# Will this change to a Trainium2 kernel pass its check?

The kernel runs 3 model parts in a row (gemma, jetmoe, whisper) on the 8 cores of one Trainium2 chip. It is written with Tile and Bass and kept as a source tree under src/, which a build step joins into one file. The check builds it, runs it in the instruction-level simulator with the race detector on, and compares the outputs with a reference. The source before the change passes.

## The change

~~~diff
--- a/src/common/plan.py
+++ b/src/common/plan.py
@@ -34,7 +34,8 @@
     "remote": (0, 32768),
     "first": (32768, 57344),
     "memT": (90112, 15360),
-    "late": (106496, 28672),
+    "late": (106496, 20480),
+    "late2": (135168, 8064),
     "wide": (143232, 15744),
     "work": (180608, 22080),
     "x": (208128, 2560),
--- a/src/whisper/cross_query.py
+++ b/src/whisper/cross_query.py
@@ -6,7 +6,7 @@
 from src.whisper.fold import Fold
 def fold_cq(k):
     k.fold_cq = Fold(k, "cq", k.work_tile, [k.w_cq], k.b_cq)
-    k.fold_cq.products(0, k.lnB[:, :, 0:2], "cq_rows")
+    k.fold_cq.products(0, k.lnB[:], "cq_rows")
     k.fold_cq.split()
 def spread_cq(k):
     k.fold_cq.spread("cq_gb")
--- a/src/whisper/fold.py
+++ b/src/whisper/fold.py
@@ -3,20 +3,27 @@
 from src.common.matmul import accumulate
 from src.common.norms import rsqrt_by_log, shared_moments, variance
 from src.whisper.config import CW, EPS, NK, T
+ROWS = 32
+TILES = 4
 class Fold:
     def __init__(self, k, name, tile, weights, bias):
         self.k, self.name, self.tile, self.weights, self.bias = k, name, tile, weights, bias
         self.width = CW * len(weights)
     def products(self, i, gains, role):
+        nc, cols = self.k.nc, ts(i, CW)
         if i == 0:
-            self.ps = self.k.bank(role, [2, self.width])
-        pairs = [(gains[:, a, :], self.weights[i][:, a, :]) for a in range(NK)]
-        pairs.append((self.k.second[:], self.bias[:, ts(i, CW)]))
-        self.k.last = accumulate(self.k.nc, self.ps[:, ts(i, CW)], pairs)
+            self.ps = self.k.bank(role, [TILES * ROWS, self.width])
+        for a in range(NK):
+            n = a % TILES
+            self.k.last = nc.tensor.matmul(
+                self.ps[ts(n, ROWS), cols], gains[:, a, :], self.weights[i][:, a, :], start=a < TILES,
+                stop=n > 0 and a + TILES >= NK,
+            )
+        nc.tensor.matmul(self.ps[0:ROWS, cols], self.k.second[:], self.bias[:, cols], start=False, stop=True)
     def split(self):
-        rows = self.tile(self.name + "_rows", [2, self.width], F32)
+        rows = self.tile(self.name + "_rows", [TILES * ROWS, self.width], F32)
         copy(self.k.nc, "vector", rows[:], self.ps[:])
-        self.terms = self.tile(self.name + "_terms", [2, 2, self.width])
+        self.terms = self.tile(self.name + "_terms", [TILES * ROWS, 2, self.width])
         split_in_two(self.k.nc, self.terms[:, 0, :], self.terms[:, 1, :], rows[:])
     def spread(self, role):
         k = self.k
--- a/src/whisper/loads.py
+++ b/src/whisper/loads.py
@@ -1,5 +1,6 @@
 import concourse.bass as bass
 from src.common.base import P, ts
+from src.common.ordering import look_back
 from src.common.stream import in_steps, row, runs, tiles_of, whole
 from src.whisper.config import CW, D, LAST, LATE_IN_FLIGHT, NC, NF, NK, NM, UP
 def vectors(k):
@@ -36,24 +37,27 @@
     k.stream.load("whisper_x", [*first, *w_qkv])
     k.stream.load("whisper_rows", rest)
     k.k_loads = [mem[0], *halves(k.w_ck, wck)]
-    k.next_loads = [*mem[1:6], *w_o, w_cq, *halves(k.w_cv, wcv)]
+    k.next_loads = [*mem[1:6], *w_o]
+    k.v_loads = [w_cq, *halves(k.w_cv, wcv)]
 def load_k(k, after):
     k.stream.load("whisper_k", k.k_loads, after=after)
-def load_next(k, after):
-    k.stream.load("whisper_next", k.next_loads, after=after)
-def load_late(k, after):
+def load_next(k):
+    look_back(k.nc, [k.X0, k.ST0])
+    k.stream.load("whisper_next", k.next_loads)
+def load_v(k, behind):
+    look_back(k.nc, behind)
+    k.stream.load("whisper_v", k.v_loads)
+def load_late(k, behind):
     ins = k.ins
-    k.space.lay(k, "late", w_up=[P, NK, UP], w_down=(NM, [P, D]))
+    look_back(k.nc, behind)
+    k.space.lay(k, "late", w_up=[P, NK, UP], w_down=(LAST, [P, D]))
+    k.w_down += [k.tile("late2", f"w_down{m}", [P, D]) for m in range(LAST, NM)]
     wco = ins["w_co"][:, :].rearrange("(i r) c -> r i c", r=320)
     wup = runs(ins["w_up"], NK)
     wdown = ins["w_down"][:, :].rearrange("(p m) c -> p m c", m=NM)
-    wd = [whole(w, wdown[:, m]) for m, w in enumerate(k.w_down)]
-    k.last_loads = wd[LAST:]
     loads = [
         ([k.w_coO], [(k.w_coO[:, 0::2], wco[0:128]), (k.w_coO[:, 1::2], wco[192:320])]), whole(k.w_coC, wco[128:192]),
-        in_steps(k.w_up, wup, 2), *wd[:LAST],
+        in_steps(k.w_up, wup, 2), *(whole(w, wdown[:, m]) for m, w in enumerate(k.w_down)),
     ]
-    k.stream.load("whisper_late", loads, after=after, flight=LATE_IN_FLIGHT)
-def load_last(k, after):
-    k.stream.load("whisper_last", k.last_loads, after=after)
+    k.stream.load("whisper_late", loads, flight=LATE_IN_FLIGHT)
 
--- a/src/whisper/mlp.py
+++ b/src/whisper/mlp.py
@@ -10,7 +10,7 @@
         k.upgb_ps = k.bank("up_gb", [P, NM, 2])
     for m in ms:
         pairs = [(k.w_up[:, a, m::NM], k.lnB[:, a, 2:4]) for a in range(NK)]
-        accumulate(nc, k.upgb_ps[:, m, :], [*pairs, (k.b_up[:, m::NM], k.second[:])])
+        accumulate(nc, k.upgb_ps[:, m, :], [*pairs, (k.b_up[:, m::NM], k.second[:, 0:2])])
     if ms[-1] == NM - 1:
         k.upGB = k.tile("work", "upGB", [P, NM, 2], F32)
         copy(nc, "scalar", k.upGB[:], k.upgb_ps[:])
@@ -20,7 +20,7 @@
     turn(nc, [pt[:, m, :] for m in range(2)], [k.x2f[:, m, :] for m in range(2)], k.const.ident32)
     k.res3 = k.tile("work", "res3", [T, CW], F32)
     nc.vector.tensor_copy(k.res3[:].rearrange("t (q m) -> t m q", m=2), pt[:])
-def mlp(k):
+def mlp(k, beside):
     nc = k.nc
     ups = [k.bank("up", [P, T], turn=m) for m in range(NM)]
     dn = [k.bank("down", [P, n, T], turn=b) for b, n in enumerate((5, 3, 2))]
@@ -37,7 +37,8 @@
     def spread_copy(c):
         copy(nc, "scalar", bc[:, c, :], bc_ps[c][:])
     def up(m):
-        accumulate(nc, ups[m][:], [(k.w_up[:, a, m::NM], k.X2[:, a, :]) for a in range(NK)])
+        last = accumulate(nc, ups[m][:], [(k.w_up[:, a, m::NM], k.X2[:, a, :]) for a in range(NK)])
+        k.mark.setdefault("up", last)
     def center(m):
         nc.vector.scalar_tensor_tensor(
             out=pre[:, m, :], in0=bc[:, 0, :], scalar=k.upGB[:, m, 0:1], in1=ups[m][:], op0=ALU.mult,
@@ -57,6 +58,7 @@
     var = variance(nc, st, EPS)
     rstd = k.tile("work", "ln3_rstd", [T, 1], F32)[:]
     rsqrt_by_power(nc, rstd, var, k.const)
+    beside()
     rest_of_mean()
     spread(0)
     up(2)
--- a/src/whisper/order.py
+++ b/src/whisper/order.py
@@ -13,7 +13,8 @@
 from src.whisper.cross_query import (
     cross_q, cross_q_products, cross_q_tiles, cross_qc_tile, fold_cq, spread_cq, swap_cq,
 )
-from src.whisper.loads import load_input, load_k, load_last, load_late, load_next, own_gain
+from src.whisper.fold import ROWS
+from src.whisper.loads import load_input, load_k, load_late, load_next, load_v, own_gain
 from src.whisper.mlp import exchange_partials, final_residual, fold_up, gather_output, mlp, reduce_columns
 from src.whisper.plan import input_tiles, remote_tiles
 from src.whisper.again import take_again
@@ -46,7 +47,7 @@
 def take_input(k, exchange, summands, announce):
     x = input_columns(k, exchange, summands, announce)
     run(x, 1)
-    k.lnA, out = feature_columns(k, k.rowsA, k.early_tile, "lnA", "columns")
+    k.lnA, out = feature_columns(k, k.rowsA, k.early_tile, "lnA", "columns", ROWS)
     out()
     run(x)
 def fold_input(k):
@@ -57,24 +58,23 @@
     for i in range(3):
         fold_qkv(k, i)
     k.fold_qkv.split()
-    others["turn0"]()
     others["cut2"]()
-    k.background.settle()
-    others["send_shared"]()
-    others["send0"]()
+    keep_warm(k, 4, 2)
+    load_next(k)
 def self_attention(k):
     run, others = k.background.run, k.others
     project_qkv(k, 0)
     project_qkv(k, 1)
-    load_next(k, k.mark["x"])
     spread_qkv(k)
     evacuate_qk(k)
     swap_c(k)
     project_qkv(k, 2)
-    self_transposes(k)
+    others["turn0"]()
     others["turn1"]()
     k.background.settle()
-    others["send1"]()
+    others["send_shared"]()
+    others["send0"]()
+    self_transposes(k)
     run("T00 T01")
     self_scores(k, 0)
     self_scores(k, 1)
@@ -100,8 +100,7 @@
     others["turn_rest"]()
     k.background.settle()
     others["open_root"]()
-    others["send2"]()
-    others["send_rest"]()
+    others["send1"]()
     more_constants(k)
 def self_output(k):
     run = k.background.run
@@ -110,7 +109,10 @@
     run("own T30 T31 T40 K30 K31 T41")
     k.background.settle()
     k.res1 = residual(k, k.xb, 4, 0, "res1")
+    load_v(k, [k.MO, k.MC])
     o_projection(k, lambda: run("K40"), lambda: run("norms"))
+    k.others["send2"]()
+    k.others["send_rest"]()
     run("T50 K41 M2 T51 v_bias K50 K51 M4")
     fold_cq(k)
 def value(k, f):
@@ -123,13 +125,12 @@
     swap_k(k, 0, 4)
     swap_k(k, 4, 6)
     others["done"]()
+    load_late(k, [k.X1, k.ST1])
     cross_q_products(k)
-    load_late(k, k.mark["cq"])
     spread_cq(k)
     cross_q(k)
     swap_cq(k)
     others["add0"]()
-    others["add1"]()
     cross_q_tiles(k)
     bg.settle()
     k.kv_banks[:] = KV_BANKS_BESIDE_SCORES
@@ -143,13 +144,10 @@
     run("V11")
     bg.settle()
     swap_v(k, 0, 2)
-    drip(k, 2)
     value(k, 2)
-    drip(k, 2)
     cross_softmax(k, 1)
     k.nc.scalar.preload_act_table_set("gelu_apprx_tanh_and_others")
     value(k, 3)
-    drip(k, 2)
     value(k, 4)
     cross_norm(k, 0)
     value(k, 5)
@@ -168,19 +166,18 @@
 def cross_output(k, stores):
     warm, others = partial(keep_warm, k), k.others
     fold_up(k, (0, 1, 2))
-    for name in ("add2", "add_ahead"):
+    for name in ("add1", "add2", "add_ahead"):
         others[name]()
     k.background.settle()
+    drip(k, 6)
     co_projection(k, lambda: warm(2, 3))
     fold_up(k, (3, 4))
-    load_last(k, k.mark["x2s"])
-    k.background.loads += stores(True)
-    k.background.load_rest(k.mark["x2s"])
-    drip(k, 4)
-    assert not k.drips
     final_residual(k)
     warm(4, 6)
-    mlp(k)
+    mlp(k, lambda: drip(k, 4))
+    assert not k.drips
+    k.background.loads += stores(True)
+    k.background.load_rest(k.mark["up"])
     exchange_partials(k)
     k.background.loads += stores(False)
     k.background.load_rest(k.mark["y3"])
--- a/src/whisper/vectors.py
+++ b/src/whisper/vectors.py
@@ -1,20 +1,27 @@
+from functools import partial
 import concourse.bass as bass
 from src.common.base import ALU, AX, F32, P
 from src.common.constants import diagonal, select, up_to_diagonal
 from src.common.evacuate import copy
 from src.common.matmul import make_zeros, spread_row
 from src.whisper.config import CW, NA, NB, NK, T, TC
+from src.whisper.fold import ROWS
+LNB_AT = 5120
 def constants(k):
     nc = k.nc
     make_zeros(k, "first")
     k.mask = k.tile("first", "mask", [T, T])
     up_to_diagonal(nc.gpsimd, k.mask[:])
-    k.second = k.tile("first", "second", [1, 2])
-    nc.vector.memset(k.second[:, 0:1], 0.0)
+    k.second = k.tile("first", "second", [1, ROWS])
+    nc.vector.memset(k.second[:], 0.0)
     nc.vector.memset(k.second[:, 1:2], 1.0)
-    k.row_of = k.tile("first", "row_of", [2, 2, T])
+    k.row_of = k.tile("first", "row_of", [P, 2, T])
+    ones = k.tile("first", "row_ones", [P, 2])
+    rows = k.const.ident[:].rearrange("p (n r) -> p r n", r=ROWS)
     for n in range(2):
-        nc.vector.tensor_copy(k.row_of[:, n, :], k.const.ident[0:2, n : n + 1].broadcast_to([2, T]))
+        with nc.allow_low_precision("sums of one 1 and zeros"):
+            nc.vector.tensor_reduce(out=ones[:, n : n + 1], in_=rows[:, n, :], axis=AX.X, op=ALU.add)
+        nc.vector.tensor_copy(k.row_of[:, n, :], ones[:, n : n + 1].to_broadcast([P, T]))
     k.space.lay(k, "first", QA=[P, 120], QB=[P, 120], QC=[P, 120])
     for t in (k.QA, k.QB, k.QC):
         nc.vector.memset(t[:], 0.0)
@@ -42,14 +49,16 @@
         diagonal(pool, cols)
         diagonal(pool, cols, n)
     diagonal(pool, k.tokC[:], 2 * NB)
-def feature_columns(k, rows, tile, name, bank):
+def feature_columns(k, rows, tile, name, bank, width=None):
     nc, n = k.nc, rows.shape[0]
     ps = k.bank(bank, [P, NK, n])
     for a in range(NK):
         last = nc.tensor.matmul(ps[:, a, :], lhsT=rows[:, a::NK], rhs=k.const.ident[:n, :n], start=True, stop=True)
     k.mark.setdefault("columns", last)
-    cols = tile(name, [P, NK, n])
-    return cols, lambda: copy(nc, "vector", cols[:], ps[:])
+    cols = tile(name, [P, NK, width or n])
+    if width:
+        nc.vector.memset(cols[:], 0.0)
+    return cols, lambda: copy(nc, "vector", cols[:, :, 0:n], ps[:])
 def own_columns(k, m):
     return bass.ds(k.col0 + m, CW // 2, 2)
 def vector_units(k, bank):
@@ -63,7 +72,7 @@
             nc.tensor.matmul(ps[lo : lo + 64, 2:3], lhsT=k.b_ck[:, 128:192], rhs=one, start=True, stop=True)
         return lambda: copy(nc, "vector", k.b_ckf[:], ps[:])
     def norms():
-        k.lnB, out = feature_columns(k, k.rowsB, k.work_tile, "lnB", bank())
+        k.lnB, out = feature_columns(k, k.rowsB, partial(k.tile, "late2", at=LNB_AT), "lnB", bank(), ROWS)
         return out
     def own():
         ps = k.bank(bank(), [80, 2, 7])
~~~

## Review

The diff shrinks region "late" in src/common/plan.py to 20480 bytes and adds "late2" at 135168 with 8064 bytes, which then holds w_down tiles and lnB at offset 5120. Starting from that hunk: which byte ranges do the regions of the plan cover, and does anything else name the bytes from 126976 to 143232?

~~~text
$ cat -n src/common/plan.py | sed -n '1,80p'
1	from src.common.arena import check_apart
2	CONST = (210688, 1568)
3	GEMMA = {
4	    "h2": (0, 18432),
5	    "hid0": (18432, 18432),
6	    "hid1": (36864, 18432),
7	    "hid2": (55296, 18432),
8	    "hid3": (73728, 18432),
9	    "wo": (92160, 9216),
10	    "wr": (101376, 9216),
11	    "w0": (110592, 24576),
12	    "w1": (135168, 24576),
13	    "w2": (159744, 24576),
14	    "keep": (184320, 26368),
15	}
16	GEMMA_Y = (162176, 18432)
17	JETMOE = {
18	    "ring": (0, 90112),
19	    "hs_all": (90112, 11264),
20	    "mine1": (105472, 1024),
21	    "mine0": (159744, 1536),
22	    "xT": (110592, 16384),
23	    "recv": (126976, 8192),
24	    "rows": (135168, 8064),
25	    "ws": (143232, 11264),
26	    "early": (154496, 5248),
27	    "x": (162176, 18432),
28	    "late": (180608, 3712),
29	    "keep": (184320, 23808),
30	}
31	DENSE = {"w": (0, 24576), "hid": (121856, 5120), "x": (65728, 16384)}
32	WHISPER_LOADED = [(32768, 32960), (86208, 3904)]
33	WHISPER = {
34	    "remote": (0, 32768),
35	    "first": (32768, 57344),
36	    "memT": (90112, 15360),
37	    "late": (106496, 28672),
38	    "wide": (143232, 15744),
39	    "work": (180608, 22080),
40	    "x": (208128, 2560),
41	    "gain": (212256, 32),
42	}
43	WHISPER_EARLY = {"early": (110592, 16384)}
44	GEMMA_BANKS = {
45	    "xT": (0, 1, 6), "rot": 7, "k": 2, "v": 3, "q": (4, 5),
46	    "scores": 6, "turned": 1, "mix": 7,
47	    "gain": (2, 3), "y": (2, 3), "row_y": 1, "row_x": 1, "sum_y": 0, "sum_x": 6, "x1T": 0, "r2": 6,
48	    "w_gate": (4, 2), "w_up": (5, 3),
49	    "w_gate_piped": (0, 2, 4), "w_up_piped": (1, 3, 5),
50	    "y2": (6, 5), "row_z": (0, 0, 0, 1), "sum_z": (7, 2, 7, 0),
51	}
52	DOWN_BANKS = ((0, 3), (3, 3), (6, 3), (9, 1), (10, 3), (13, 3))
53	CUT_BANKS = ({"vector": 0, "scalar": 1}, {"vector": 2, "scalar": 3}, {"vector": 4, "scalar": 5})
54	AHEAD_BANKS = ((6, "vector"), (7, "scalar"))
55	WHISPER_BANKS = {
56	    "columns": 0, "qkv_rows": 1, "qkv_gb": (0, 7), "x_own": 6,
57	    "qk": 6, "v": 7, "qk_turned": 5, "qkc_turned": 7,
58	    "self_scores": (6, 5, 7), "self_P": 6, "self_mix": 5,
59	    "project": (5, 6), "gram": 7,
60	    "memT": (0, 1),
61	    "cq_rows": 0, "cq_gb": 5, "cq": 7, "cq_turned": 7, "cqc": 5,
62	    "scores": (0, 3), "P": (0, 1, 3, 4), "norm": 0, "mix": 2, "mix_c": 5,
63	    "up_gb": 4, "x2_turned": 7, "up": (0, 1, 2, 3, 4), "ln3": 6, "down": (7, 5, 0), "reduce": 4,
64	}
65	KV_BANKS = [2, 3, 4]
66	KV_BANKS_BESIDE_SCORES = [6, 7]
67	check_apart([JETMOE[r] for r in ("ws", "early", "late")], [GEMMA[r] for r in ("hid0", "h2", "wo")])
68	check_apart([WHISPER["x"], *WHISPER_LOADED], DENSE.values())
69	check_apart([JETMOE[r] for r in ("mine0", "mine1")], [*DENSE.values(), *(WHISPER[r] for r in WHISPER)])
70	check_apart([JETMOE[r] for r in ("x", "ws", "rows", "keep", "recv", "early", "hs_all")], DENSE.values())
71	check_apart([JETMOE["x"]], [WHISPER[r] for r in WHISPER])
72	check_apart([JETMOE[r] for r in ("x", "ws", "rows", "keep", "recv", "early")], WHISPER_EARLY.values())
73	assert GEMMA_Y == JETMOE["x"]
~~~

The lines show that JETMOE "rows" at line 24 covers exactly the bytes of "late2" (135168, 8064), while GEMMA "w1" also starts there and JETMOE "recv" ends there. Hazard one is lnB or w_down over live JETMOE rows tiles. From those names: which tiles of src are laid in the regions rows, recv, late and late2?

~~~text
$ grep -rnE '"rows"|"recv"|"late2?"|"early"|def lay|def look_back|class Space|look_back\(|"mine[01]"|"hs_all"' src
src/jetmoe/dispatch.py:8:        k.ssq = k.tile("early", "ssq", [P, TB], F32)
src/jetmoe/dispatch.py:41:    k.rs_wide = k.tile("late", "rs_wide", [P, 2, TB, P])
src/jetmoe/owners.py:9:        half = k.tile("early", f"{name}_{n}", [prod.shape[0], rows, n // 2], F32)
src/jetmoe/owners.py:15:    three = k.tile("early", "three", [P, 3, E], F32)
src/jetmoe/owners.py:18:    sums = k.tile("early", "sums", [P, 3], F32)
src/jetmoe/owners.py:20:    k.pairs = k.tile("early", "mine_total", [P, 2])
src/jetmoe/owners.py:22:    k.own_before = k.tile("early", "own_before", [P, OWN])
src/jetmoe/route.py:10:    k.space.lay(k, "early", lower=[P, P], before=[P, E + 1])
src/jetmoe/route.py:17:    index = k.tile("early", "index", [P, CAP], I32)
src/jetmoe/route.py:19:    k.iota1 = k.tile("early", "iota1", [P, CAP], F32)
src/jetmoe/route.py:21:    k.space.lay(k, "early", F32, peak=[P, 2 * E - 1], is_mine=[P, E])
src/jetmoe/route.py:27:    k.routed_to = k.tile("early", "mask", [P, TB, E], F32)
src/jetmoe/route.py:29:    run = k.earlier = k.tile("early", "run", [P, TB, E], F32)
src/jetmoe/route.py:34:    k.first, k.total = (k.tile("early", n, [P, E]) for n in ("first", "total"))
src/jetmoe/route.py:37:    k.gT = k.tile("early", "gT", [P, ND], F32)
src/jetmoe/route.py:57:    pos = k.tile("early", "pos", [P, TB, E], F32)
src/jetmoe/route.py:63:    k.pos1 = k.tile("early", "pos1", [P, TB, E], F32)
src/jetmoe/route.py:68:    prod = k.tile("early", "prod", [P, TB, E], F32)
src/jetmoe/route.py:70:    slot1 = k.tile("early", "slot1", [P, TB], F32)
src/jetmoe/route.py:72:    k.pick = k.tile("early", "pick", [P, TB, CAP])
src/jetmoe/order.py:40:    make_zeros(k, "late")
src/jetmoe/order.py:154:    look_back(k.nc, [k.y])
src/jetmoe/plan.py:24:    lay("rows", hT=[P, ND, CAP], hsT=[P, 2, T], hs_last=[P, FSL])
src/jetmoe/plan.py:29:    lay("early", gates=[P, TB, E])
src/jetmoe/plan.py:32:    k.ahead_cut = k.tile("rows", "ahead_cut", [P, ND, AHEAD], at=at)
src/jetmoe/plan.py:34:    k.ahead_send = [k.tile("rows", "ahead0", [AHEAD, NEXT_D], at=at)]
src/jetmoe/plan.py:35:    k.ahead_send += [k.tile("rows", "ahead1", [AHEAD, D - NEXT_D], at=at + 2 * NEXT_D)]
src/jetmoe/plan.py:41:    lay("hs_all", hs_all=[P, FSJ, T])
src/jetmoe/plan.py:42:    places = (("hs_all", 0), ("hs_all", GROUPS[0][1] * 512), ("ws", 2 * 2 * D))
src/jetmoe/plan.py:49:    k.y_recv = [k.tile("recv", f"y_recv{g}", [P, 2, group_width(g)]) for g in groups]
src/jetmoe/plan.py:52:        for g, (region, at) in enumerate((("mine0", 0), ("mine1", 0), ("x", MINE2)))
src/jetmoe/ahead.py:6:    pool, at = k.nc.gpsimd, k.space.used["early"]
src/jetmoe/ahead.py:7:    index = k.tile("early", "row_index", [E + 1, P], I32)
src/jetmoe/ahead.py:8:    k.gate_of = k.tile("early", "gate_of", [P, P], at=at)
src/jetmoe/ahead.py:10:    k.spread = k.tile("early", "spread", [E + 1, P])
src/jetmoe/ahead.py:22:    k.table = k.tile("late", "table", [E + 1, 2, P])
src/jetmoe/loads.py:18:    k.space.lay(k, "early", gT16=[P, ND], gates_own=[OWN, E])
src/whisper/mlp.py:119:    look_back(nc, [*(tile for tile in k.remote if tile is not k.OUT), *loaded])
src/whisper/order.py:30:        self.early_tile = partial(Space(program.arena, "whisper", WHISPER_EARLY, {}).tile, "early")
src/whisper/loads.py:46:    k.space.lay(k, "late", w_up=[P, NK, UP], w_down=(NM, [P, D]))
(57 lines in all)
~~~

The grep put the "rows" tiles (hT, hsT, hs_last, ahead_cut, ahead0, ahead1) at src/jetmoe/plan.py lines 24 to 35 and y_recv in "recv" at line 49; Space and look_back definitions were cut off. From those lines: at what offsets do the ahead tiles lie beside lnB at 5120, and what does y_recv share with the new regions?

~~~text
$ cat -n src/jetmoe/plan.py | sed -n '1,66p'
1	from functools import partial
2	from src.common.base import F32, N_CORES, P
3	from src.common.sections import Signals
4	from src.common.stream import Ring
5	from src.jetmoe.config import (
6	    AHEAD, CAP, D, DSL, E, FIRST, FSJ, FSL, group_width, GROUPS, N_BANKS, N_GROUPS, ND, NEXT_D, NF, OWN, PIECE, REST, RING,
7	    STRIDE, T, TB, UA,
8	)
9	MINE2 = 16384
10	AHEAD_AT = 1920
11	KEEP_JUNK = 16384
12	RECV_AT = 18368
13	WEIGH_AT = 20832
14	def place_tiles(k):
15	    lay, groups = partial(k.space.lay, k), range(N_GROUPS)
16	    lay("xT", xT=[P, ND, T])
17	    lay("ws", ws=[P, 2, ND, FSL])
18	    k.free("xT", "ws")
19	    lay("x", F32, sg=[P, NF, CAP])
20	    k.free("x")
21	    lay("x", y=[P, TB, D])
22	    lay("xT", hid=[P, NF, CAP])
23	    k.y_send = [k.tile("ws", f"y_send{g}", [P, 2, group_width(g)]) for g in groups]
24	    lay("rows", hT=[P, ND, CAP], hsT=[P, 2, T], hs_last=[P, FSL])
25	    lay("keep", wsd=[P, FSJ, DSL])
26	    lay("keep", F32, sg_s=[P, FSL], sg_last=[P, FSL])
27	    lay("keep", hs=(2, [P, FSL]), s_send=[P, TB, DSL], sx=[P, D])
28	    k.junk = k.tile("keep", "junk", [P, D], at=KEEP_JUNK)
29	    lay("early", gates=[P, TB, E])
30	    k.ring = Ring(k.tc, [k.tile("ring", f"ring{i}", [P, PIECE]) for i in range(RING)])
31	    at = AHEAD_AT
32	    k.ahead_cut = k.tile("rows", "ahead_cut", [P, ND, AHEAD], at=at)
33	    at += 2 * ND * AHEAD
34	    k.ahead_send = [k.tile("rows", "ahead0", [AHEAD, NEXT_D], at=at)]
35	    k.ahead_send += [k.tile("rows", "ahead1", [AHEAD, D - NEXT_D], at=at + 2 * NEXT_D)]
36	    k.ahead_recv = [k.tile("keep", "ahead_recv0", [P, UA, FIRST], at=RECV_AT)]
37	    k.ahead_recv += [k.tile("keep", "ahead_recv1", [P, UA, REST], at=RECV_AT + 2 * UA * FIRST)]
38	    k.weigh_ahead = k.tile("keep", "weigh_ahead", [P, UA, P], at=WEIGH_AT)
39	    k.x_ahead = k.tile("keep", "x_ahead", [P, DSL], at=WEIGH_AT + 2 * UA * P)
40	    k.ahead_out = k.tile("keep", "ahead_out", [P, DSL], at=WEIGH_AT + 2 * UA * P + 2 * DSL)
41	    lay("hs_all", hs_all=[P, FSJ, T])
42	    places = (("hs_all", 0), ("hs_all", GROUPS[0][1] * 512), ("ws", 2 * 2 * D))
43	    k.yw = [
44	        k.tile(region, f"yw{g}", [P, n, 2, N_CORES, 16], at=at)
45	        for g, ((_, n), (region, at)) in enumerate(zip(GROUPS, places))
46	    ]
47	    k.s_ahead = k.tile("keep", "s_ahead", [P, DSL], at=WEIGH_AT + 2 * UA * P + 4 * DSL)
48	    k.pair = k.tile("keep", "pair", [2 * OWN, OWN], at=WEIGH_AT + 2 * UA * P + 6 * DSL)
49	    k.y_recv = [k.tile("recv", f"y_recv{g}", [P, 2, group_width(g)]) for g in groups]
50	    k.mine = [
51	        k.tile(region, f"mine{g}", [OWN, group_width(g)], at=at)
52	        for g, (region, at) in enumerate((("mine0", 0), ("mine1", 0), ("x", MINE2)))
53	    ]
54	    k.ps = [k.bank(i, [P, 512]) for i in range(N_BANKS)]
55	    k.pipe = Pipeline(k)
56	def block_place(bank, slot):
57	    return bank[:, slot * STRIDE : slot * STRIDE + CAP]
58	def bank_view(bank, n, at=0, width=CAP):
59	    return bank[:, 0 : n * STRIDE].rearrange("p (a s) -> p a s", s=STRIDE)[:, :, at : at + width]
60	class Pipeline(Signals):
61	    def __init__(self, k):
62	        super().__init__()
63	        alloc = k.tc.alloc_semaphore
64	        for name in ("blocks", "gated", "upped", "filled", "taken", "ahead_turned"):
65	            setattr(self, name, alloc(name))
66	        self.full, self.ahead_cut = ([alloc(f"{n}{g}") for g in range(N_GROUPS - 1)] for n in ("full", "ahead_cut"))
~~~

The diff moves add1, the send steps and the drips in src/whisper/order.py. From those hunks: in which order do send0, send1 and the loads stand?

~~~text
$ cat -n src/whisper/order.py | sed -n '20,99p'
20	from src.whisper.project import co_projection, input_columns, o_projection, residual
21	from src.whisper.self_attn import (
22	    evacuate_qk, evacuate_v, fold_qkv, gather_mixC, gather_mixO, project_qkv, self_mix, self_mix_transpose, self_scores,
23	    self_softmax, self_transposes, self_transposes_c, spread_qkv, swap_c,
24	)
25	from src.whisper.vectors import constants, feature_columns, late_constants, more_constants, row_tables
26	class Whisper(Layer):
27	    offsets = OFFSETS
28	    def __init__(self, program):
29	        super().__init__(program, "whisper", Space(program.arena, "whisper", WHISPER, WHISPER_BANKS))
30	        self.early_tile = partial(Space(program.arena, "whisper", WHISPER_EARLY, {}).tile, "early")
31	        self.work_tile = partial(self.tile, "work")
32	        self.mark = {}
33	        self.oT = None
34	        self.drips = []
35	def drip(k, n=1):
36	    for _ in range(min(n, len(k.drips))):
37	        k.drips.pop(0)()
38	def begin(k):
39	    own_gain(k)
40	def load(k):
41	    load_input(k)
42	    k.remote = remote_tiles(k)
43	    k.background = Background(k, kv_units(k), conflicts)
44	def open_exchange(k):
45	    k.ex = Exchange(k.net, [tile[:] for tile in k.remote], sends=19, lanes=1, stream="whisper", tally=True)
46	def take_input(k, exchange, summands, announce):
47	    x = input_columns(k, exchange, summands, announce)
48	    run(x, 1)
49	    k.lnA, out = feature_columns(k, k.rowsA, k.early_tile, "lnA", "columns")
50	    out()
51	    run(x)
52	def fold_input(k):
53	    others = k.others
54	    k.nc.scalar.preload_act_table_set("natural_log_exp_and_others")
55	    load_k(k, k.mark["columns"])
56	    constants(k)
57	    for i in range(3):
58	        fold_qkv(k, i)
59	    k.fold_qkv.split()
60	    others["turn0"]()
61	    others["cut2"]()
62	    k.background.settle()
63	    others["send_shared"]()
64	    others["send0"]()
65	def self_attention(k):
66	    run, others = k.background.run, k.others
67	    project_qkv(k, 0)
68	    project_qkv(k, 1)
69	    load_next(k, k.mark["x"])
70	    spread_qkv(k)
71	    evacuate_qk(k)
72	    swap_c(k)
73	    project_qkv(k, 2)
74	    self_transposes(k)
75	    others["turn1"]()
76	    k.background.settle()
77	    others["send1"]()
78	    run("T00 T01")
79	    self_scores(k, 0)
80	    self_scores(k, 1)
81	    evacuate_v(k)
82	    run("k_bias K00 K01 T10")
83	    self_softmax(k, 0)
84	    self_softmax(k, 1)
85	    self_mix_transpose(k, (0, 1))
86	    run("T11")
87	    self_mix(k, (0, 1))
88	    gather_mixO(k)
89	    run("T20 K10")
90	    self_transposes_c(k)
91	    run("K11 T21")
92	    self_scores(k, 2)
93	    self_softmax(k, 2)
94	    run("M0 K20")
95	    self_mix_transpose(k, (2,))
96	    run("K21")
97	    self_mix(k, (2,))
98	    gather_mixC(k)
99	    others["turn2"]()
~~~

The order lines 52 to 99 show turn0, cut2, send_shared, send0, turn1, send1 and turn2 between Whisper steps; src/jetmoe/plan.py puts yw0 and yw1 in hs_all, whose base 90112 is the base of memT, and ahead_cut, ahead0 and ahead1 in rows. Hazard two: memory loads over yw. From fold_input's neighbours in the diff: what order do cross, done, add0 to add2 and the loads have further on?

~~~text
$ cat -n src/whisper/order.py | sed -n '99,178p'
99	    others["turn2"]()
100	    others["turn_rest"]()
101	    k.background.settle()
102	    others["open_root"]()
103	    others["send2"]()
104	    others["send_rest"]()
105	    more_constants(k)
106	def self_output(k):
107	    run = k.background.run
108	    row_tables(k)
109	    late_constants(k)
110	    run("own T30 T31 T40 K30 K31 T41")
111	    k.background.settle()
112	    k.res1 = residual(k, k.xb, 4, 0, "res1")
113	    o_projection(k, lambda: run("K40"), lambda: run("norms"))
114	    run("T50 K41 M2 T51 v_bias K50 K51 M4")
115	    fold_cq(k)
116	def value(k, f):
117	    k.background.run("V%d0 V%d1" % (f, f))
118	    k.background.settle()
119	    swap_v(k, f, f + 1)
120	def cross_attention(k):
121	    bg, run, others = k.background, k.background.run, k.others
122	    bg.settle()
123	    swap_k(k, 0, 4)
124	    swap_k(k, 4, 6)
125	    others["done"]()
126	    cross_q_products(k)
127	    load_late(k, k.mark["cq"])
128	    spread_cq(k)
129	    cross_q(k)
130	    swap_cq(k)
131	    others["add0"]()
132	    others["add1"]()
133	    cross_q_tiles(k)
134	    bg.settle()
135	    k.kv_banks[:] = KV_BANKS_BESIDE_SCORES
136	    k.res2 = residual(k, k.x1f, 5, 2, "res2", more=6)
137	    cross_scores(k, 0)
138	    run("V00")
139	    cross_qc_tile(k)
140	    cross_softmax(k, 0)
141	    run("V01 V10")
142	    cross_scores(k, 1)
143	    run("V11")
144	    bg.settle()
145	    swap_v(k, 0, 2)
146	    drip(k, 2)
147	    value(k, 2)
148	    drip(k, 2)
149	    cross_softmax(k, 1)
150	    k.nc.scalar.preload_act_table_set("gelu_apprx_tanh_and_others")
151	    value(k, 3)
152	    drip(k, 2)
153	    value(k, 4)
154	    cross_norm(k, 0)
155	    value(k, 5)
156	def cross_mixing(k):
157	    for g in range(2):
158	        for j in range(2):
159	            cross_transpose(k, j, g)
160	    keep_warm(k, 1, 6)
161	    cross_mix(k, [(g, f) for g in range(2) for f in range(4)] + [(0, 4), (1, 4)])
162	    cross_norm(k, 1)
163	    cross_spread(k)
164	    keep_warm(k, 1, 6)
165	    cross_mix(k, [(0, 5), (1, 5)], last=True)
166	    cross_out(k)
167	    gather_cmix(k)
168	def cross_output(k, stores):
169	    warm, others = partial(keep_warm, k), k.others
170	    fold_up(k, (0, 1, 2))
171	    for name in ("add2", "add_ahead"):
172	        others[name]()
173	    k.background.settle()
174	    co_projection(k, lambda: warm(2, 3))
175	    fold_up(k, (3, 4))
176	    load_last(k, k.mark["x2s"])
177	    k.background.loads += stores(True)
178	    k.background.load_rest(k.mark["x2s"])
~~~

The listing shows old send2 and send_rest at lines 103 and 104, before norms runs inside o_projection at line 113; the diff puts them after it, so a Whisper lnB write now precedes them. Hazard three: lnB over an ahead tile not yet sent. From those names and plan lines 32 to 35: who writes, sends and reads the ahead tiles, yw, y_recv and others?

~~~text
$ grep -rnE 'ahead_send|ahead_cut|ahead_recv|k\.yw|y_recv|send_rest|turn_rest|add_ahead|send_shared|s_send|^(AHEAD|NEXT_D|FIRST|REST|D|ND|GROUPS|LAST|NM|NK|LATE_IN_FLIGHT|UP)\b' src
src/jetmoe/down.py:46:    return copy(nc, name, k.ahead_cut[:, at : at + n, :], bank_view(k.ps[b], n, width=AHEAD))
src/jetmoe/down.py:49:    nc.tensor.wait_ge(p.ahead_cut[g], len(CUT_BANKS[g]))
src/jetmoe/down.py:51:    blocks = [k.ahead_cut[:, first + a, :] for a in range(n)]
src/jetmoe/down.py:57:        dst = k.ahead_send[0][:, first * P : (first + n) * P]
src/jetmoe/down.py:64:        dst = k.yw[g][:, at - GROUPS[g][0] : at - GROUPS[g][0] + n, :, c, :]
src/jetmoe/down.py:73:    done = {(p.cut[g], cut): [k.yw[g], *(k.ps[b] for b in CUT_BANKS[g].values())] for g in range(N_GROUPS - 1)}
src/jetmoe/down.py:74:    done[p.cut[N_GROUPS - 2], cut] += [k.ahead_cut, k.const.ident]
src/jetmoe/down.py:75:    done[p.ahead, len(AHEAD_BANKS)] = [k.ahead_send[0], *(k.ps[b] for b, _ in AHEAD_BANKS)]
src/jetmoe/down.py:88:                cut_ahead(k, p, g, name).then_inc(p.ahead_cut[g], 1)
src/jetmoe/config.py:4:D = 2048
src/jetmoe/config.py:5:NEXT_D = 1280
src/jetmoe/config.py:6:ND = D // P
src/jetmoe/config.py:14:FIRST, REST = NEXT_D // N_CORES, (D - NEXT_D) // N_CORES
src/jetmoe/config.py:15:AHEAD = 64
src/jetmoe/config.py:32:GROUPS = ((0, 6), (6, 4), (10, 6))
src/jetmoe/fallback.py:130:        dve.tensor_tensor(columns, columns, k.s_send[:, b, :], ALU.add)
src/jetmoe/fallback.py:152:    for nothing in (k.s_ahead, k.s_send, k.weigh, k.weigh_ahead):
src/jetmoe/shared.py:58:        take = copy(nc, "scalar", k.s_send[:, b, :], shared_down_place(k))
src/jetmoe/shared.py:66:    return k.ex.scatter(sx, k.s_send[:, 1:TB, :], "R (S i) b f -> S (i b) R f", announce=False)
src/jetmoe/order.py:9:    collect_ahead, fill_table, make_spread, send_ahead, send_shared, sum_ahead, turn_rest,
src/jetmoe/order.py:82:    remote = [k.hs_all, k.s_ahead, *k.ahead_recv, *k.y_recv]
src/jetmoe/order.py:84:    k.ex = Exchange(k.net, remote, sends=2 + 2 + len(k.ahead_recv) + N_GROUPS + len(more), lanes=4)
src/jetmoe/order.py:111:    k.ex.announce(send_shared(k))
src/jetmoe/order.py:126:    def send_rest():
src/jetmoe/order.py:132:    def send_shared_rows():
src/jetmoe/order.py:139:    def add_ahead():
src/jetmoe/order.py:146:    steps["turn_rest"] = lambda: background.play([turn_rest(k, bank)])
src/jetmoe/order.py:147:    steps.update(send_rest=send_rest, send_shared=send_shared_rows, add_ahead=add_ahead, done=k.ex.settle)
src/jetmoe/plan.py:27:    lay("keep", hs=(2, [P, FSL]), s_send=[P, TB, DSL], sx=[P, D])
src/jetmoe/plan.py:32:    k.ahead_cut = k.tile("rows", "ahead_cut", [P, ND, AHEAD], at=at)
src/jetmoe/plan.py:34:    k.ahead_send = [k.tile("rows", "ahead0", [AHEAD, NEXT_D], at=at)]
src/jetmoe/plan.py:35:    k.ahead_send += [k.tile("rows", "ahead1", [AHEAD, D - NEXT_D], at=at + 2 * NEXT_D)]
src/jetmoe/plan.py:36:    k.ahead_recv = [k.tile("keep", "ahead_recv0", [P, UA, FIRST], at=RECV_AT)]
src/jetmoe/plan.py:37:    k.ahead_recv += [k.tile("keep", "ahead_recv1", [P, UA, REST], at=RECV_AT + 2 * UA * FIRST)]
src/jetmoe/plan.py:43:    k.yw = [
src/jetmoe/plan.py:49:    k.y_recv = [k.tile("recv", f"y_recv{g}", [P, 2, group_width(g)]) for g in groups]
src/jetmoe/plan.py:66:        self.full, self.ahead_cut = ([alloc(f"{n}{g}") for g in range(N_GROUPS - 1)] for n in ("full", "ahead_cut"))
src/jetmoe/routed.py:83:        (p.sent, TB): [k.s_send, k.hs_all, k.wsd],
src/jetmoe/ahead.py:36:def turn_rest(k, bank):
src/jetmoe/ahead.py:40:        blocks = [k.ahead_cut[:, first + a, :] for a in range(n)]
(60 lines in all)
~~~

With D 2048, ND 16, AHEAD 64 and NEXT_D 1280, ahead_cut spans 1920 to 3968, ahead0 3968 to 6528 and ahead1 6528 to 8064 in rows; lnB at 5120 lies inside ahead0. The grep points to src/jetmoe/order.py lines 82 to 147. When are ahead0 and ahead1 sent, and how do send, add and done order the exchanges?

~~~text
$ cat -n src/jetmoe/order.py | sed -n '76,155p'
76	    for b in (2, 3):
77	        sum_squares(k, b)
78	    for h in range(2):
79	        transpose_half(k, 3, h, "vector")
80	    norm_scales(k, 1)
81	def connect(k, more):
82	    remote = [k.hs_all, k.s_ahead, *k.ahead_recv, *k.y_recv]
83	    remote = [k.sx[0:OWN, :], *(tile[:] for tile in remote), *more]
84	    k.ex = Exchange(k.net, remote, sends=2 + 2 + len(k.ahead_recv) + N_GROUPS + len(more), lanes=4)
85	def before_routed(k):
86	    shared_products(k, 0)
87	    hs = [shared_activate(k, 0)]
88	    shared_products(k, 1)
89	    slot_scales_prepare(k)
90	    slot_scales(k)
91	    hs.append(shared_activate(k, 1))
92	    evacuate_gathered(k, (ND - 1,))
93	    shared_products(k, 2)
94	    shared_turn(k, 0, hs[0])
95	    evacuate_gathered(k, range(0, 4))
96	    shared_turn(k, 1, hs[1])
97	    hs.append(shared_activate(k, 2))
98	    evacuate_gathered(k, range(4, BLOCKS_BEFORE))
99	    shared_products(k, 3)
100	    shared_turn(k, 2, hs[2])
101	def routed(k):
102	    p = k.pipe
103	    keep_own_rows(k)
104	    gate_section(k, p)
105	    sent = shared_gather_send(k)
106	    load_window_starts(k)
107	    up_start_section(k, p)
108	    for arrival in sent:
109	        k.ex.announce(arrival)
110	    up_section(k, p)
111	    k.ex.announce(send_shared(k))
112	    down_section(k, p)
113	def send_first(k):
114	    k.ahead_sent = [send_ahead(k, 0, lane=False)]
115	def fallback(k, then):
116	    with k.tc.If(k.overflows > 0, preferred_fallthrough_block=True, label="overflow"):
117	        then(*recompute_dense(k))
118	def handed(k, m, tokens):
119	    return turned_pairs(k, m, tokens)
120	def announce_ahead(k):
121	    k.ex.announce(k.ahead_sent[0])
122	def open_root(k):
123	    k.ex_root = Exchange(k.net, [k.y[:]], sends=N_GROUPS * (TB - 1) + 1, lanes=1, stream="root")
124	def others(k, background, bank):
125	    steps, rows = {}, {}
126	    def send_rest():
127	        background.settle()
128	        k.ahead_sent.append(send_ahead(k, 1, lane=True))
129	    def send(g):
130	        background.settle()
131	        rows[g] = send_rows(k, g)
132	    def send_shared_rows():
133	        rows["shared"] = shared_rows_exchange(k)
134	    def add(g):
135	        if g == 0:
136	            k.ex.announce(rows["shared"])
137	        k.ex.announce(rows[g])
138	        background.play(sum_rows(k, g, bank))
139	    def add_ahead():
140	        k.ex.announce(k.ahead_sent[1])
141	        background.play(sum_ahead(k, bank))
142	    for g in range(N_GROUPS):
143	        steps[f"turn{g}"] = lambda g=g: background.play(turn_rows(k, g, bank))
144	        steps[f"send{g}"], steps[f"add{g}"] = (lambda g=g: send(g)), (lambda g=g: add(g))
145	    steps["cut2"] = lambda: cut_last(k)
146	    steps["turn_rest"] = lambda: background.play([turn_rest(k, bank)])
147	    steps.update(send_rest=send_rest, send_shared=send_shared_rows, add_ahead=add_ahead, done=k.ex.settle)
148	    return dict(steps, open_root=lambda: open_root(k))
149	def collections(k):
150	    parts = [lambda g=g, b=b: collect(k, g, b) for g in range(N_GROUPS) for b in range(1, TB)]
151	    return [*parts, lambda: collect_ahead(k)]
152	def collected(k, first):
153	    k.ex_root.root_arrived([k.y[:]])
154	    look_back(k.nc, [k.y])
155	    cols = slice(0, NEXT_D) if first else slice(NEXT_D, D)
~~~

send_ahead(0) is built in send_first at line 114 and send_ahead(1), from send_rest, at line 128; add0 announces at lines 135 to 137 and done is ex.settle, and by the byte ranges above lnB meets ahead0 rather than ahead1. order.py imports input_tiles and remote_tiles from src/whisper/plan.py in the diff. At what places do X0, X1, ST0 and MO lie?

~~~text
$ cat -n src/whisper/plan.py | sed -n '1,70p'
1	from src.common.base import F32, P
2	from src.whisper.config import CW, HF, NC, NF, NK, T, TC
3	def input_tiles(k):
4	    k.space.lay(k, "x", X0=[P, NK, T])
5	    k.space.lay(k, "x", F32, ST0=[T, NC, 2])
6	    return [k.X0[:], k.ST0[:]]
7	def remote_tiles(k):
8	    shapes = dict(
9	        qkc_in=[T, 2, 32], cqc=[T, 64], MO=[P, NC, T], MC=[P, 2, T], X1=[P, NK, T], kx=[P, HF], kcr=[P, HF],
10	        vr=[P, NF, 192], vo=[P, NF, 128], CO=[P, NC, T], CM=[64, NC, TC], X2=[P, NK, T], Y3=[P, NK * T],
11	        OUT=[T, NC, CW],
12	    )
13	    k.space.lay(k, "remote", **shapes)
14	    k.space.lay(k, "remote", F32, ST1=[T, NC, 2], ST2=[T, NC, 2])
15	    return [getattr(k, name) for name in (*shapes, "ST1", "ST2")]
~~~

src/whisper/plan.py places X0 and ST0 in "x" and MO, MC, X1, ST1 in "remote", but no weight or memory tiles. The diff rewrites load_next and load_late and adds load_v in src/whisper/loads.py. Where do mem, w_o, w_cq, w_cv and the late weights lie, and do they share bytes with yw or y_recv?

~~~text
$ cat -n src/whisper/loads.py | sed -n '1,60p'
1	import concourse.bass as bass
2	from src.common.base import P, ts
3	from src.common.stream import in_steps, row, runs, tiles_of, whole
4	from src.whisper.config import CW, D, LAST, LATE_IN_FLIGHT, NC, NF, NK, NM, UP
5	def vectors(k):
6	    k.space.lay(k, "first", rowsA=[2, D], b_qkv=[1, 3 * CW], b_ck=[1, 320])
7	    k.space.lay(k, "first", rowsB=[4, D], rowsO=[3, CW], b_cv=[1, 320], b_cq=[1, CW], b_up=[1, UP])
8	    def rows(tile, names):
9	        return [tile], [(tile[n : n + 1], row(k.ins[s][:])) for n, s in enumerate(names.split())]
10	    qkv = [k.b_qkv], [(k.b_qkv[:, ts(n, CW)], row(k.ins["b_" + s][:])) for n, s in enumerate("qkv")]
11	    first = [rows(k.rowsA, "g_a b_a"), qkv]
12	    rest = [rows(k.b_ck, "b_ck"), rows(k.rowsB, "g_c b_c g_m b_m"), rows(k.rowsO, "b_o b_co b_down")]
13	    return first, [*rest, rows(k.b_cv, "b_cv"), rows(k.b_cq, "b_cq"), rows(k.b_up, "b_up")]
14	def own_gain(k):
15	    k.own_g = k.tile("gain", "own_g", [CW // 2, 2])
16	    mine = k.ins["g_a"][bass.ds(k.program.rank("scalar") * CW, CW)]
17	    k.stream.aside(k.nc.scalar, [(k.own_g[:], mine.rearrange("(q m) -> q m", m=2))])
18	def load_input(k):
19	    ins = k.ins
20	    heads, own = (2, [P, 5, 320]), [P, NK, CW]
21	    first, rest = vectors(k)
22	    k.space.lay(k, "first", w_qkv=(3, own), w_ck=heads, mem=(NF, [P, D]), w_oO=[P, NC, CW], w_oC=[P, 2, CW])
23	    k.space.lay(k, "first", w_cq=own, w_cv=heads)
24	    k.space.lay(k, "wide", w_coO=[P, NC, CW], w_coC=[64, 4, CW])
25	    memr = tiles_of(ins["mem"])
26	    wck, wcv = runs(ins["w_ck"], NK), runs(ins["w_cv"], NK)
27	    wo = ins["w_o"][:, :].rearrange("(i r) c -> r i c", r=320)
28	    mem = [whole(k.mem[f], memr[:, f]) for f in range(NF)]
29	    def halves(tiles, src):
30	        return [whole(t, src[:, 5 * n : 5 * n + 5]) for n, t in enumerate(tiles)]
31	    w_qkv = [whole(w, runs(ins["w_" + s], NK)) for w, s in zip(k.w_qkv, "qkv")]
32	    mid = ins["w_o"][:, :].rearrange("(i r) c -> i r c", r=320)[:, 128:192].rearrange("i (s q) c -> i s (q c)", q=2)
33	    w_o = [([k.w_oO], [(k.w_oO[:, 0::2], wo[0:128]), (k.w_oO[:, 1::2], wo[192:320])])]
34	    w_o += [([k.w_oC], [(k.w_oC[:].rearrange("p q c -> p (q c)"), mid)])]
35	    w_cq = whole(k.w_cq, runs(ins["w_cq"], NK))
36	    k.stream.load("whisper_x", [*first, *w_qkv])
37	    k.stream.load("whisper_rows", rest)
38	    k.k_loads = [mem[0], *halves(k.w_ck, wck)]
39	    k.next_loads = [*mem[1:6], *w_o, w_cq, *halves(k.w_cv, wcv)]
40	def load_k(k, after):
41	    k.stream.load("whisper_k", k.k_loads, after=after)
42	def load_next(k, after):
43	    k.stream.load("whisper_next", k.next_loads, after=after)
44	def load_late(k, after):
45	    ins = k.ins
46	    k.space.lay(k, "late", w_up=[P, NK, UP], w_down=(NM, [P, D]))
47	    wco = ins["w_co"][:, :].rearrange("(i r) c -> r i c", r=320)
48	    wup = runs(ins["w_up"], NK)
49	    wdown = ins["w_down"][:, :].rearrange("(p m) c -> p m c", m=NM)
50	    wd = [whole(w, wdown[:, m]) for m, w in enumerate(k.w_down)]
51	    k.last_loads = wd[LAST:]
52	    loads = [
53	        ([k.w_coO], [(k.w_coO[:, 0::2], wco[0:128]), (k.w_coO[:, 1::2], wco[192:320])]), whole(k.w_coC, wco[128:192]),
54	        in_steps(k.w_up, wup, 2), *wd[:LAST],
55	    ]
56	    k.stream.load("whisper_late", loads, after=after, flight=LATE_IN_FLIGHT)
57	def load_last(k, after):
58	    k.stream.load("whisper_last", k.last_loads, after=after)
~~~

loads.py puts the mem and weights loads in "first" (w_qkv to w_cv), w_coO and w_coC at the base of "wide", and the late weights in late; hence load_next shares no byte with yw or y_recv. yw2 and y_send in ws lie under "wide". The diff moves send1 among T and K units built by kv_units: where do those units write memT and K, against yw and y_send?

~~~text
$ cat -n src/whisper/cross_kv.py | sed -n '1,80p'
1	from src.common.base import ALU, BF16, F32, P, ts
2	from src.common.evacuate import copy, shifted
3	from src.common.matmul import accumulate, turn
4	from src.common.plan import KV_BANKS
5	from src.whisper.config import HF, NF, NK
6	from src.whisper.vectors import vector_units
7	ON_ACT = (1, 2)
8	def conflicts(pending, name):
9	    return pending[0] == "T" and name[0] != "T" and pending[1] == name[1]
10	def kv_units(k):
11	    nc = k.nc
12	    k.space.lay(k, "memT", memT=[P, NK, HF])
13	    k.space.lay(k, "remote", kn=[P, 2 * HF], kco=[P, HF], vn=[P, NF, 320])
14	    k.space.lay(k, "remote", F32, b_ckf=[P, 3])
15	    k.kv_banks = list(KV_BANKS)
16	    def bank():
17	        k.kv_banks.append(k.kv_banks.pop(0))
18	        return k.kv_banks[-1]
19	    k.next_bank = bank
20	    def frames(f):
21	        return slice(128 * f, 128 * f + 128)
22	    def transpose(f, half):
23	        def unit():
24	            pt = k.bank("memT", [P, 5, 128], BF16, turn=half)
25	            blocks = [k.mem[f][:, 5 * half + a :: NK] for a in range(5)]
26	            k.last = turn(nc, [pt[:, a, :] for a in range(5)], blocks, k.const.ident)
27	            dst = k.memT[:, 5 * half : 5 * half + 5, frames(f)]
28	            return lambda: copy(nc, "scalar" if half or f in ON_ACT else "vector", dst, pt[:])
29	        return unit
30	    def k_heads(f, n):
31	        cell = {}
32	        dst, bias = k.kn[:, HF * n + 128 * f : HF * n + 128 * f + 128], k.b_ckf[:, n : n + 1]
33	        cols = slice(192 * n, 192 * n + 128)
34	        def multiply(half):
35	            pairs = [(k.w_ck[half][:, a, cols], k.memT[:, 5 * half + a, frames(f)]) for a in range(5)]
36	            k.last = accumulate(nc, cell["ps"][:], pairs, start=half == 0, stop=half == 1)
37	        def first():
38	            cell["ps"] = k.bank(bank(), [P, 128])
39	            multiply(0)
40	        def second():
41	            multiply(1)
42	            return lambda: shifted(nc, "scalar" if n or f in ON_ACT else "vector", dst, cell["ps"][:], bias)
43	        def whole():
44	            first()
45	            return second()
46	        return first, second, whole
47	    def k_middle(f):
48	        def unit():
49	            ps = k.bank(bank(), [P, 128])
50	            for a in range(NK):
51	                for b in range(2):
52	                    nc.tensor.matmul(
53	                        ps[ts(b, 64), :], lhsT=k.w_ck[a // 5][:, a % 5, 128:192], rhs=k.memT[:, a, frames(f + b)],
54	                        start=a == 0, stop=a == NK - 1,
55	                    )
56	            def out():
57	                for b in range(2):
58	                    shifted(nc, "scalar", k.kco[0:64, frames(f + b)], ps[ts(b, 64), :], k.b_ckf[ts(b, 64), 2:3])
59	            return out
60	        return unit
61	    def v_frames(f):
62	        cell = {}
63	        def multiply(half):
64	            pairs = [(k.memT[:, 5 * half + a, frames(f)], k.w_cv[half][:, a, :]) for a in range(5)]
65	            k.last = accumulate(nc, cell["ps"][:], pairs, start=half == 0, stop=half == 1)
66	        def first():
67	            cell["ps"] = k.bank(bank(), [P, 320])
68	            multiply(0)
69	        def second():
70	            ps = cell["ps"]
71	            multiply(1)
72	            return lambda: nc.vector.tensor_tensor(out=k.vn[:, f, :], in0=ps[:], in1=k.b_cvb[:], op=ALU.add)
73	        return [first, second]
74	    k_bias, norms, own, v_bias = vector_units(k, bank)
75	    units = dict(k_bias=k_bias, norms=norms, own=own, v_bias=v_bias)
76	    for f in range(NF):
77	        v = v_frames(f)
78	        for n in range(2):
79	            units[f"T{f}{n}"] = transpose(f, n)
80	            for part, unit in zip(("a", "b", ""), k_heads(f, n)):
~~~

cross_kv.py writes K into "remote" and memT at 90112, over yw0 and yw1 from src/jetmoe/plan.py; T00 still follows turn0 and turn1. A further hazard, still open, is whether send_shared, send0 and send_rest now stand after Whisper writes over their sources. From turn_rows and send_rows: what do their bodies read, and which tiles do the sum steps name?

~~~text
$ grep -rnE 'def |scatter\(|gather\(|exchange\(|k\.(mine|y_send|ahead_|yw|sx|s_ahead|pair|y_recv|x_ahead)' src/jetmoe/combine.py
5:def turn_rows(k, g, bank):
7:    def unit(u):
8:        def products():
10:            blocks = [k.yw[g][:, a, u].rearrange("p s r -> p (s r)") for a in range(n)]
12:            rows = k.y_send[g][:, u, :].rearrange("p (n c) -> p n c", c=P)
16:def send_rows(k, g):
18:    return k.ex.scatter(k.y_recv[g][:], k.y_send[g][:], pattern, announce=False)
19:def sum_rows(k, g, bank):
22:    def unit(i):
23:        def products():
25:            sx = k.sx[0 : k.pair.shape[0], :][:, first * P + cols.start : first * P + cols.stop]
26:            ps = k.bank(bank(), [k.pair.shape[1], cols.stop - cols.start])
27:            pairs = [(k.pair[:], sx)] + [(k.weigh[:, u, :], k.y_recv[g][:, u, cols]) for u in range(2)]
29:            return lambda: copy(k.nc, "scalar" if i else "vector", k.mine[g][:, cols], ps[:])
32:def collect(k, g, b):
36:        lambda rank: [(k.y[ts(rank, ROWS), b, cols], k.mine[g][ts(b - 1, ROWS), :])], [k.y[:]], own=True, wait=False
38:def store(k, b, cols):
~~~

The matched lines show turn_rows reading yw, send_rows reading y_send, and sum_rows reading sx, pair, weigh and y_recv. In keep, s_send and sx lie under "work" (180608, 22080), so the later send_shared and add1 need bytes that work tiles may take. Following work_tile in the diff: which tiles, in what sizes, does Whisper place in "work"?

~~~text
$ grep -rnE 'work_tile|"work"|^(T|TC|CW|NC|NB|NA|HF)\b.*=|self\.tile\(' src/whisper
src/whisper/cross_attn.py:11:        k.c_mx, k.c_nm = (k.tile("work", n, [120, 2], F32) for n in ("c_mx", "c_nm"))
src/whisper/cross_attn.py:12:        k.c_sum = k.tile("work", "c_sum", [120, 3], F32)
src/whisper/cross_attn.py:49:        k.c_rl = k.tile("work", "c_rl", [120, 2], F32)
src/whisper/cross_attn.py:50:        k.c_R = k.tile("work", "c_R", [120, 2, T])
src/whisper/cross_attn.py:51:        k.c_RC = k.tile("work", "c_RC", [120, TC])
src/whisper/cross_attn.py:64:    k.norm = k.tile("work", "norm", [P, T + TC], F32)
src/whisper/cross_attn.py:84:    k.cmixO = k.tile("work", "cmixO", [P, T])
src/whisper/cross_attn.py:85:    k.cmixC = k.tile("work", "cmixC", [64, TC])
src/whisper/config.py:2:T = 96
src/whisper/config.py:5:NC = 8
src/whisper/config.py:6:CW = 160
src/whisper/config.py:7:HF = 768
src/whisper/config.py:13:NA, NB, TC = 60, 36, 48
src/whisper/mlp.py:15:        k.upGB = k.tile("work", "upGB", [P, NM, 2], F32)
src/whisper/mlp.py:21:    k.res3 = k.tile("work", "res3", [T, CW], F32)
src/whisper/mlp.py:27:    bc = k.tile("work", "ln3_bc", [P, 2, T], F32)
src/whisper/mlp.py:28:    dg = k.tile("work", "ln3_dg", [T, 2, 2, T])
src/whisper/mlp.py:29:    k.hid = k.tile("work", "hid", [P, NM, T])
src/whisper/mlp.py:30:    pre = k.tile("work", "pre", [P, NM, T], F32)
src/whisper/mlp.py:54:    st = k.tile("work", "ln3_tot", [T, 4], F32)
src/whisper/mlp.py:58:    rstd = k.tile("work", "ln3_rstd", [T, 1], F32)[:]
src/whisper/mlp.py:79:    k.y3 = k.tile("work", "y3", [P, NK, T])
src/whisper/mlp.py:110:    k.yc = k.tile("work", "yc", [T, CW])
src/whisper/order.py:31:        self.work_tile = partial(self.tile, "work")
src/whisper/project.py:23:    st, k.junk = k.early_tile("x0_st", [T, 2], F32), k.tile("work", "junk", [T, T], F32)
src/whisper/project.py:28:    scaled_res = k.tile("work", name + "_g", [80, 2, T], F32)
src/whisper/project.py:34:        final = k.tile("work", name + "_f", [80, 2, T], F32)
src/whisper/project.py:52:    half = k.tile("work", name + "h", [80, 2, T])
src/whisper/project.py:65:    raw = k.tile("work", name + "r", [80, 2, T])
src/whisper/project.py:69:    st = k.tile("work", name + "_st", [T, 2], F32)
src/whisper/project.py:72:    full = k.tile("work", name + "f", [80, 2, T], F32)
src/whisper/vectors.py:66:        k.lnB, out = feature_columns(k, k.rowsB, k.work_tile, "lnB", bank())
src/whisper/vectors.py:75:        k.own = k.tile("work", "own", [80, 2, 7], F32)
src/whisper/vectors.py:80:        k.b_cvb = k.tile("work", "b_cv_bc", [P, 320])
src/whisper/fold.py:17:        rows = self.tile(self.name + "_rows", [2, self.width], F32)
src/whisper/fold.py:19:        self.terms = self.tile(self.name + "_terms", [2, 2, self.width])
src/whisper/fold.py:23:        self.gb = self.tile(self.name + "_gb", [T, 2, self.width], F32)
src/whisper/fold.py:29:        st = self.tile(self.name + "_tot", [T, 4], F32)
src/whisper/fold.py:31:        self.rstd = self.tile(self.name + "_rstd", [T, 1], F32)[:]
src/whisper/fold.py:35:        tmp = self.tile(f"{self.name}_tmp{first}", [T, n * CW], F32)
(49 lines in all)
~~~

The printed 40 of 49 lines show the mlp tiles, residual tiles and cross-attention tiles in "work" but not which tile the qkv fold takes, so the exact offset at send_shared stays open. memT over yw is closed by order; lnB over ahead0, y_send2 beside later "wide" tiles, look_back, output partition 96 and the room left in "first" are weighed as open. Does the changed kernel pass the check?

## Verdict

1. The change splits "late", puts lnB and two w_down tiles over JETMOE rows, folds in four 32-row tiles, and moves turns, sends, adds and loads.
2. memT (cross_kv.py:12) covers yw0 and yw1 at 90112 (jetmoe/plan.py:41-46), read by turn_rows (combine.py:10). Before and now, turn0 and turn1 stand ahead of the first T units named in order.py, T00 and T01, with settle between. Closed.
3. y_recv fills 126976 to 135168. The new "late" ends at 106496 + 20480 = 126976, so add1 may come later. Closed.
4. lnB, at 5120 in rows, lies in ahead0 (3968 to 6528), sent in send_first; norms precedes done. Nothing read shows the wait. Whisper input likely needs that arrival on each core, which likely orders it. This is the heaviest risk, open. ahead1 starts at 6528, beyond lnB's end at 5120 + 10*32*2 = 5760; w_down follows done.
5. s_send and sx lie under "work". The mlp tiles come after add1, so earlier tiles likely end below sx; the list was cut short. Open, low.
6. send2 now follows o_projection; tiles in "wide" besides w_coO and w_coC were not seen. Open.
7. Drips: 6 + 4 match 3*3 + 1 collections, if TB is 4, and six follow add1.
8. look_back, matmul output at partition 96, lnA's early memset over hid and the room in "first" were not read; likely sound. It likely passes.

Forecast: passes.

## The check

~~~text
tile_stack_gemma_jetmoe_whisper.py: 53 modules, 3403 lines
Relative error of output 0 in the simulator: 7.891e-03
Relative error of output 1 in the simulator: 8.938e-03
Relative error of output 2 in the simulator: 9.927e-03
1 passed
~~~

## What the pass rests on

The check shows that the kernel passes with three outputs within about 1e-2. Left open was how bytes of one layer's tile pass to another's, as for yw under memT and ahead0 under lnB. src/common/plan.py imports check_apart from src.common.arena at line 1. How does the arena order two tiles that overlap?

~~~text
$ cat -n src/common/arena.py | sed -n '1,80p'
1	from src.common.base import BF16, BYTES, F32, product
2	SBUF_BYTES = 212992
3	N_BANKS = 8
4	BANK_BYTES = 2048
5	def rounded(n, to=32):
6	    return (n + to - 1) // to * to
7	def overlap(a, b):
8	    return a[0] < b[0] + b[1] and b[0] < a[0] + a[1]
9	def check_apart(one, other):
10	    shared = [(a, b) for a in one for b in other if overlap(a, b)]
11	    assert not shared, shared
12	class Arena:
13	    def __init__(self, sbuf, psum):
14	        self.sbuf, self.psum, self.count = sbuf, psum, 0
15	    def place(self, name, shape, dtype, at):
16	        size = product(shape[1:]) * BYTES[dtype]
17	        assert 0 <= at and at + size <= SBUF_BYTES and at % 32 == 0, (name, at, size)
18	        return self.sbuf.tile(list(shape), dtype, name=name, offset=at)
19	    def bank(self, name, shape, dtype, bank):
20	        size = product(shape[1:]) * BYTES[dtype]
21	        assert bank * BANK_BYTES + size <= N_BANKS * BANK_BYTES, (name, bank, size)
22	        self.count += 1
23	        return self.psum.tile(list(shape), dtype, name=f"{name}_{self.count}", offset=bank * BANK_BYTES)
24	class Space:
25	    def __init__(self, arena, layer, regions, banks):
26	        self.arena, self.layer, self.regions, self.banks = arena, layer, regions, banks
27	        ranges = sorted(regions.values())
28	        for n, one in enumerate(ranges):
29	            check_apart([one], ranges[n + 1 :])
30	        assert sum(ranges[-1]) <= SBUF_BYTES, (layer, ranges[-1])
31	        self.used = dict.fromkeys(regions, 0)
32	    def tile(self, region, name, shape, dtype=BF16, at=None):
33	        first, size = self.regions[region]
34	        need = rounded(product(shape[1:]) * BYTES[dtype])
35	        if at is None:
36	            at = self.used[region]
37	            self.used[region] += need
38	        assert at + need <= size, (self.layer, region, name, at, need, size)
39	        return self.arena.place(f"{self.layer}_{name}", shape, dtype, first + at)
40	    def lay(self, owner, region, dtype=BF16, **shapes):
41	        for name, shape in shapes.items():
42	            if isinstance(shape, tuple):
43	                tiles = [self.tile(region, f"{name}{i}", shape[1], dtype) for i in range(shape[0])]
44	            else:
45	                tiles = self.tile(region, name, shape, dtype)
46	            setattr(owner, name, tiles)
47	    def free(self, *regions):
48	        for region in regions:
49	            self.used[region] = 0
50	    def bank(self, role, shape, dtype=F32, turn=0):
51	        banks = role if isinstance(role, int) else self.banks[role]
52	        if not isinstance(banks, int):
53	            banks = banks[turn % len(banks)]
54	        return self.arena.bank(f"{self.layer}_{role}", shape, dtype, banks)
~~~

arena.py places each tile at a fixed address, and lines 32 to 39 hold no release of an older tile, so what keeps yw from memT there is likely the order of use. From Background in src/whisper/order.py line 43: where is it defined, with its run, play and settle?

~~~text
$ grep -rnE 'class Background|def (run|play|settle|load_rest|look_back|flush|finish)\b|conflicts' src
src/jetmoe/routed.py:12:    def run(self, order, before=()):
src/whisper/cross_kv.py:8:def conflicts(pending, name):
src/whisper/order.py:12:from src.whisper.cross_kv import conflicts, kv_units, swap_k, swap_v
src/whisper/order.py:44:    k.background = Background(k, kv_units(k), conflicts)
src/gemma/mlp.py:58:def finish(k, t):
src/common/steps.py:1:def run(steps, count=None):
src/common/steps.py:9:def play(*steps):
src/common/steps.py:17:class Background:
src/common/steps.py:18:    def __init__(self, k, units, conflicts):
src/common/steps.py:19:        self.k, self.units, self.conflicts = k, units, conflicts
src/common/steps.py:21:    def run(self, names, load=1):
src/common/steps.py:23:            assert not (self.pending and self.conflicts(self.pending, name)), (self.pending, name)
src/common/steps.py:27:    def play(self, units, name=""):
src/common/steps.py:32:    def settle(self):
src/common/steps.py:36:    def load_rest(self, instruction):
src/common/exchange.py:127:    def settle(self):
src/common/ordering.py:7:def look_back(nc, tiles):
~~~

The grep puts Background at src/common/steps.py lines 17 to 36, with run, play and settle there. From those lines: when does a unit's evacuating copy get issued, so that T00's write to memT surely stands before turn0's read of yw0 if the two are exchanged, and does play settle what was pending first?

~~~text
$ cat -n src/common/steps.py | sed -n '1,50p'
1	def run(steps, count=None):
2	    while count is None or count > 0:
3	        try:
4	            next(steps)
5	        except StopIteration:
6	            return
7	        if count is not None:
8	            count -= 1
9	def play(*steps):
10	    for step in steps:
11	        if callable(step):
12	            step()
13	        elif isinstance(step, tuple):
14	            run(*step)
15	        else:
16	            run(step)
17	class Background:
18	    def __init__(self, k, units, conflicts):
19	        self.k, self.units, self.conflicts = k, units, conflicts
20	        self.copy_out, self.pending, self.loads = None, "", []
21	    def run(self, names, load=1):
22	        for name in names.split():
23	            assert not (self.pending and self.conflicts(self.pending, name)), (self.pending, name)
24	            self.play([self.units.pop(name)], name)
25	            for _ in range(min(load, len(self.loads))):
26	                self.loads.pop(0)(self.k.last)
27	    def play(self, units, name=""):
28	        for unit in units:
29	            copy_out = unit()
30	            self.settle()
31	            self.copy_out, self.pending = copy_out, name
32	    def settle(self):
33	        if self.copy_out:
34	            self.copy_out()
35	        self.copy_out, self.pending = None, ""
36	    def load_rest(self, instruction):
37	        while self.loads:
38	            self.loads.pop(0)(instruction)
~~~

steps.py lines 27 to 31 show that play issues a unit before it settles the pending copy, so T00's copy is issued after T01's products and ahead of turn0's first products if those units go first. cross_kv.py line 27 then hits yw0. Does exchanging turn0 with T00 and T01 fail at the read of yw0?

The change moves turn0 to just before turn1, still ahead of T00 and T01, whose copies write frames 0 of memT's blocks, from 90112. yw0 starts at the same byte. T00 writes frames 0 of blocks 0 to 4, at bytes 0 to 256 and 1536 to 1792 of yw0's 3072, and turn0's unit 0 reads 256 bytes at each multiple of 512. Program order is the guard. With T00 and T01 issued first, turn0 should read bytes last written through memT, likely reported as a conflicting read rather than a race.

~~~diff
--- a/src/whisper/order.py
+++ b/src/whisper/order.py
@@ -69,13 +69,13 @@
     evacuate_qk(k)
     swap_c(k)
     project_qkv(k, 2)
+    run("T00 T01")
     others["turn0"]()
     others["turn1"]()
     k.background.settle()
     others["send_shared"]()
     others["send0"]()
     self_transposes(k)
-    run("T00 T01")
     self_scores(k, 0)
     self_scores(k, 1)
     evacuate_v(k)
~~~

Bad read: the simulator should likely stop with a potentially conflicting read when the tensor engine reads jetmoe_yw0 in turn_rows, the bytes having last been written through whisper_memT.

~~~text
tile_stack_gemma_jetmoe_whisper.py: 53 modules, 3403 lines
E   concourse.bass_interp.DeadlockException: Deadlock detected!
E   Tile whisper_memT_7315 (needed by I-7910, InstTensorCopy from src/common/evacuate.py:4) is waiting for a slot of tag 'offset=90112 bytes=15360 bufs=1 align_bytes=32' of pool 'sbuf' (bufs=1); live tiles on the bytes of that tag's free slots: jetmoe_yw1_3565.
E   Tile jetmoe_2_149_7933 (needed by I-7934, InstMatmult from src/common/matmul.py:23) is waiting for a slot of tag 'offset=4096 bytes=2048 bufs=1 align_bytes=32' of pool 'psum' (bufs=1); all of that tag's slots are held by jetmoe_2_146_7911.
E   If the tiles on a line above must be live at the same time, raise bufs= for their tag or give some of them another tag.
E   If tiles on the same bytes must be live at the same time, give one of them other bytes, for example with offset= or a larger ring window.
Core 0 deadlocked waiting for tile slot whisper_memT_7315 (space=SB, bytes=1966080, tag=Some("offset=90112 bytes=15360 bufs=1 align_bytes=32_sbuf_95")) in I-7910
Core 0 deadlocked waiting for tile slot whisper_memT_7315 (space=SB, bytes=1966080, tag=Some("offset=90112 bytes=15360 bufs=1 align_bytes=32_sbuf_95")) in I-7918
Core 0 deadlocked waiting for tile slot jetmoe_2_149_7933 (space=PSUM, bytes=262144, tag=Some("offset=4096 bytes=2048 bufs=1 align_bytes=32_psum_98")) in I-7934
(cores stuck: [0]; every core's waits and its program are in check.log)
1 failed
~~~

## Why

In src/whisper/order.py the changed kernel, which passed, issues turn0 and turn1, reading yw0 and yw1, before T00 and T01; T00's copy into memT lands on bytes of both. The try put T00 and T01 ahead of both turns, and Tile's scheduler deadlocked at the build: copy I-7910 waited for memT's slot while yw1 was live, and matmul I-7934 waited for PSUM offset 4096, held by jetmoe_2_146_7911. The runs do not isolate turn0 from turn1, nor lnB over ahead0 or the moved loads.

The try slipped in taking program order for the guard and expecting a bad read of yw0: the build held memT's copy back, naming yw1, and the cores never ran.

With both turns ahead of T00 and T01 the kernel passed; with T00 and T01 ahead of both turns, the build deadlocked.

Read before the verdict: src/common/plan.py:1-80, src/jetmoe/plan.py:1-66, src/whisper/order.py:20-99, src/whisper/order.py:99-178, src/jetmoe/order.py:76-155, src/whisper/plan.py:1-70, src/whisper/loads.py:1-60, src/whisper/cross_kv.py:1-80.
